# Will this change to a Trainium2 kernel pass its check?

The kernel runs 4 model parts in a row (aimv2, gmlpb, mamba370, rnnt) on the 8 cores of one Trainium2 chip. It is written with Tile and Bass and kept as a source tree under src/, which a build step joins into one file. The check builds it, runs it in the instruction-level simulator with the race detector on, and compares the outputs with a reference. The source before the change passes.

## The change

~~~diff
--- a/src/common/outputs.py
+++ b/src/common/outputs.py
@@ -28,11 +28,12 @@
         y1, y0 = gather(k, ("y1_all", 768, 512, _tokens(k["y1"], ABC)), ("y0_all", 768, 1024, _tokens(k["y0_0"], ABC)))
     rest, = gather(k, ("y0_rest", 512, 1024, _last(k["y0_1"])))
     return y1, y0, rest
-def store_early(k, y1, y0, rest):
+def store_early(k, y1, y0, rest, ahead):
     outs, mark = k.outs, k.nc.dram_tensor("mark", [2, 16], BF16)
     for f in range(2):
         after = k.nc.sync.dma_start(out=mark[f:f + 1, :], in_=k[f"recv5_{f}"][0:1, 0, 0:16])
     with k.tc.issue_after(after.ins):
+        ahead()
         store(k, outs[1], y1)
         store(k, outs[0][0:768, :], y0)
         store(k, outs[0][768:1280, :], rest)
--- a/src/mamba370/sequence.py
+++ b/src/mamba370/sequence.py
@@ -14,7 +14,7 @@
         p, mix = Project(k, s), Mix(k, s, bank[5:7])
         in_order(k, s)
         s.need(nc.sync, "in4")
-        k.stream.issue("mwo11")
+        k.stream.issue("mwo01")
         rows = biases(k, k.io[0])
         p.dense("3", bank[1])
         steps.sizes(k, s, bank[7])
--- a/src/rnnt/last.py
+++ b/src/rnnt/last.py
@@ -28,20 +28,20 @@
                 at["rows0"] = own.rows(k, 0, ready[1], k.bank[2])
                 k.pe.hold(nc.sync)
                 k.stream.issue("rdn1")
-            if i > 0:
+            if i > 1:
                 rest.take(2)
-            if i == 4:
+            if i == 5:
                 at["sums"] = k.pe.n
-            if i == 6:
+            if i == 7:
                 at["rows1"] = own.rows(k, 1, at["added"], k.bank[5])
             if i == 8:
                 mlp.early(k, k.dve.n)
         def after(i):
             if i == 0:
                 own.rows_out(k, 0, at["rows0"], k.bank[2])
-            if i == 5:
+            if i == 6:
                 at["added"] = own.add(k, 1, scale, (k.bank[3], k.bank[2]), at["sums"])[1]
-            if i == 6:
+            if i == 7:
                 own.rows_out(k, 1, at["rows1"], k.bank[5])
         end = loop.loop(k, driven, between, after)
         nc.scalar.preload_act_table_set(LN_EXP)
--- a/src/schedule.py
+++ b/src/schedule.py
@@ -3,6 +3,7 @@
 from src.aimv2.dense import dense
 from src.common import exchange, outputs
 from src.common.dims import ABC
+from src.common.section import section
 from src.gmlpb import loads as gmlpb_loads
 from src.gmlpb.dense_out import dense_out
 from src.gmlpb.spatial import spatial
@@ -21,6 +22,9 @@
         7, 0, 2, 10,
         13, 1, 11, 4,
         5, 6, 8, 9, 12]
+def prefetch(k, upto):
+    with section(k, f"prefetch_{upto}"):
+        k.stream.issue(upto)
 def run(k):
     attention(k)
     turn = "R e S t -> S e R t"
@@ -35,7 +39,7 @@
     early = outputs.gather_early(k, arrived)
     sequence(k)
     exchange.send(k, *[(k[f"recv5_{f}"][:], k[f"send5_{f}"][:], "R p S l -> S p R l") for f in range(2)])
-    outputs.store_early(k, *early)
+    outputs.store_early(k, *early, lambda: prefetch(k, "mwo11"))
     last(k)
     outputs.late(k)
 
~~~

## Review

The change moves the weight prefetch of mwo11 from the sequence section to the early store, and shifts rest, sums and rows steps in rnnt/last.py by one. Which lines of src name the stream, its issue calls, and the mwo tensors?

~~~text
$ grep -rnE 'stream|mwo|rdn1' src
src/main.py:5:from src.common.stream import Stream
src/main.py:25:    k.stream = Stream(k, schedule.LOADS, schedule.SLOT)
src/aimv2/down.py:7:        k.stream.ready(nc.tensor, f"down{n}{f // 8}")
src/aimv2/down.py:20:            k.stream.ready(nc.tensor, f"down{n}{f // 8}")
src/aimv2/down.py:29:            k.stream.release(f"down{n}{j}", k.pe, k.pe.n)
src/aimv2/project.py:11:            k.stream.ready(nc.tensor, f"wo{h // 4}")
src/aimv2/project.py:27:                k.stream.release(f"wo{j}", k.pe, c)
src/aimv2/dense.py:17:        k.stream.issue("wzv")
src/aimv2/dense.py:23:        k.stream.issue("wpg")
src/aimv2/dense.py:32:        k.stream.take(nc.vector)
src/aimv2/dense.py:41:                k.stream.issue(ISSUE[g])
src/aimv2/dense.py:56:        k.stream.issue("down11")
src/aimv2/attention.py:42:        k.stream.issue("up4")
src/aimv2/gate_up.py:20:            k.stream.ready(k.nc.tensor, name)
src/aimv2/gate_up.py:28:                k.stream.release(f"{m}{f // 4}", k.pe, k.pe.n)
src/aimv2/gate_up.py:30:                k.stream.release("gu5", k.pe, k.pe.n)
src/common/section.py:6:    k.stream.restart()
src/common/exchange.py:14:    with k.tc.collective(replica_groups=CORES, shared_outs=[s[0] for s in sets], sems=len(sets), stream="outputs", alternate_barrier_sems=True) as cc:
src/gmlpb/dense_in.py:28:        k.stream.ready(nc.tensor, name)
src/gmlpb/dense_in.py:60:                k.stream.ready(nc.tensor, name)
src/gmlpb/dense_in.py:67:        k.stream.release(f"win{j}", pe, pe.n)
src/gmlpb/dense_out.py:12:        k.stream.ready(nc.tensor, "wout0", "wout1")
src/gmlpb/dense_out.py:16:                k.stream.issue("rin1")
src/gmlpb/dense_out.py:25:            k.stream.release(f"wout{h}", pe, c)
src/gmlpb/position.py:8:        k.stream.ready(g, name)
src/gmlpb/position.py:14:            k.stream.release(name, k.pool, c)
src/gmlpb/spatial.py:21:                        k.stream.issue("wout1")
src/mamba370/sequence.py:17:        k.stream.issue("mwo11")
src/mamba370/sequence.py:68:        k.stream.release("wf", k.pe, k.pe.n)
src/mamba370/own.py:44:            k.stream.ready(nc.tensor, f"mwo{n}0", f"mwo{n}1")
src/mamba370/own.py:47:                w = k[f"mwo{n}{tile // 8}"][:, tile % 8, 128 * t:128 * t + 128]
src/mamba370/own.py:53:        k.stream.release(f"mwo{n}{h}", pe, pe.n)
src/mamba370/weights.py:11:    k.stream.ready(nc.vector, name)
src/mamba370/weights.py:19:    k.stream.release(name, dve, dve(last), last=part > 0)
src/mamba370/loads.py:12:W_OUT = [[(f"mwo{n}{h}", [128, 8, 512], _out(n, h)) for h in range(2)] for n in range(2)]
src/rnnt/drive.py:7:    k.stream.ready(nc.tensor, "rin0", "rin1")
src/rnnt/drive.py:18:        k.stream.release(f"rin{h}", pe, pe.n)
src/rnnt/last.py:30:                k.stream.issue("rdn1")
src/rnnt/loop.py:25:    k.stream.ready(k.nc.tensor, "rback0", "rback1")
src/rnnt/loop.py:69:        k.stream.release(f"rback{h}", pe, pe.n)
(44 lines in all)
~~~

The grep gave the stream's users: main.py line 25 builds Stream, own.py line 44 calls ready for the mwo tensors, section.py line 6 restarts the stream. How do issue, ready, release and restart work in stream.py?

~~~text
$ cat -n src/common/stream.py | sed -n '1,80p'
1	from src.common.arena import RING, SLOT, SLOTS
2	from src.common.lanes import Lane
3	from src.common.section import finished
4	class Stream:
5	    def __init__(self, k, loads, slots):
6	        self.k, self.loads, self.next = k, loads, 0
7	        self.lane = [Lane(k.tc, f"slot{s}") for s in range(SLOTS)]
8	        self.slot = {load[0]: s for load, s in zip(loads, slots, strict=True)}
9	        self.holder, self.freed = {}, set()
10	        self.credit, self.arrival = {}, {}
11	        k.lanes += self.lane
12	        k.loose |= set(self.lane)
13	    def restart(self):
14	        self.credit, self.arrival = {}, {}
15	    def take(self, engine):
16	        name, shape, _ = self.loads[self.next]
17	        s = self.slot[name]
18	        old = self.holder.get(s)
19	        assert old is None or old in self.freed, f"{name} would overwrite {old}, which is still in use"
20	        for lane, count in self.credit.pop(s, ()):
21	            lane.hold(engine, count)
22	        self.holder[s] = name
23	        self.next += 1
24	        return self.k.place(name, RING + SLOT * s, shape)
25	    def issue(self, upto):
26	        k = self.k
27	        while upto not in self.holder.values() or self.holder[self.slot[upto]] != upto:
28	            name, _, parts = self.loads[self.next]
29	            t, lane = self.take(k.nc.sync), self.lane[self.slot[name]]
30	            for where, src in parts(k):
31	                lane.dma(k.nc.sync.dma_start(out=t[where], in_=src))
32	            self.arrival[name] = lane.n
33	            finished(k, name, (lane, lane.n))
34	    def ready(self, engine, *names):
35	        for name in names:
36	            if name in self.arrival:
37	                self.lane[self.slot[name]].hold(engine, self.arrival[name])
38	    def release(self, name, lane, count, last=True):
39	        s = self.slot[name]
40	        arrived = [(self.lane[s], self.arrival[name])] if name in self.arrival else []
41	        finished(self.k, name, *arrived, (lane, count))
42	        if last:
43	            self.credit[s] = ((lane, count),)
44	            self.freed.add(name)
~~~

The same grep put the restart of the stream at line 6 of src/common/section.py, which the change now enters through prefetch in schedule.py. What does section do on entry and on exit?

~~~text
$ cat -n src/common/section.py | sed -n '1,40p'
1	from contextlib import contextmanager
2	@contextmanager
3	def section(k, name):
4	    for lane in k.lanes:
5	        lane.restart()
6	    k.stream.restart()
7	    k.used, k.early, done = {}, {}, {}
8	    with k.tc.tile_critical(name=name, done=done):
9	        yield
10	        ends = [(lane, lane.n) for lane in k.lanes if lane.n and lane not in k.loose]
11	        for tensor_name, tensor in k.used.items():
12	            for lane, count in k.early.get(tensor_name, ends):
13	                done.setdefault((lane.sem, count), []).append(tensor[:])
14	        for lane in k.lanes:
15	            if lane.n:
16	                done.setdefault((lane.sem, lane.n), [])
17	    k.used = None
18	def finished(k, names, *at):
19	    for n in [names] if isinstance(names, str) else names:
20	        k.early[n] = at
21	def behind(k):
22	    t = k["scrap"]
23	    k.dve(k.nc.vector.memset(t[0:1, 0:1], 0.0))
24	    k.act(k.nc.scalar.copy(t[32:33, 0:1], k["eps"][32:33, :]))
25	    if k.pool.n:
26	        k.pool.hold(k.nc.gpsimd)
27	        k.pool(k.nc.gpsimd.memset(t[64:65, 0:1], 0.0))
~~~

The diff shows prefetch added to schedule.py, and main.py line 25 takes LOADS and SLOT from there. What are the load order, the slots and the order of the sections in run?

~~~text
$ cat -n src/schedule.py | sed -n '1,60p'
1	from src.aimv2 import loads as aimv2_loads
2	from src.aimv2.attention import attention
3	from src.aimv2.dense import dense
4	from src.common import exchange, outputs
5	from src.common.dims import ABC
6	from src.gmlpb import loads as gmlpb_loads
7	from src.gmlpb.dense_out import dense_out
8	from src.gmlpb.spatial import spatial
9	from src.mamba370 import loads as mamba_loads
10	from src.mamba370.sequence import sequence
11	from src.rnnt.last import last
12	from src.rnnt import loads as rnnt_loads
13	LOADS = [*gmlpb_loads.POSITION, *aimv2_loads.FIRST, *mamba_loads.W_IN, *aimv2_loads.DOWN[0], *gmlpb_loads.W_IN, *aimv2_loads.DOWN[1][:2],
14	         *gmlpb_loads.W_OUT, aimv2_loads.DOWN[1][2], *rnnt_loads.GATES, *mamba_loads.W_OUT[0], *mamba_loads.W_OUT[1], *rnnt_loads.DENSE]
15	SLOT = [*range(14), 1,
16	        0, 2, 3,
17	        4, 5, 6,
18	        7, 0, 2,
19	        8, 9,
20	        10, 11, 12,
21	        7, 0, 2, 10,
22	        13, 1, 11, 4,
23	        5, 6, 8, 9, 12]
24	def run(k):
25	    attention(k)
26	    turn = "R e S t -> S e R t"
27	    exchange.send(k, (k["recv1a"][:], k["send1a"][:], turn), (k["recv1b"][:], k["send1b"][:], turn))
28	    dense(k)
29	    exchange.send(k, (k["recv2"][0:ABC], k["gvn"][:].rearrange("p (s f) -> p s f", s=8), "R t S f -> S t R f"))
30	    spatial(k)
31	    exchange.send(k, *[(k[f"recv3_{q}"][:], k[f"send3_{q}"][:], "R f S t -> S f R t") for q in range(2)])
32	    dense_out(k)
33	    exchange.send(k, (k["recv4"][:], k["send4"][:], "R p q l -> S p R q l"))
34	    arrived = k.nc.gpsimd.tensor_copy(k["scrap"][0:1, 0:1], k["recv4"][0:1, 0, 0, 0:1])
35	    early = outputs.gather_early(k, arrived)
36	    sequence(k)
37	    exchange.send(k, *[(k[f"recv5_{f}"][:], k[f"send5_{f}"][:], "R p S l -> S p R l") for f in range(2)])
38	    outputs.store_early(k, *early)
39	    last(k)
40	    outputs.late(k)
~~~

The diff moves steps in last.py: rest.take from i above 0 to i above 1, sums from 4 to 5, rows1 from 6 to 7. What does the whole of last.py do around them?

~~~text
$ cat -n src/rnnt/last.py | sed -n '1,70p'
1	from src.common.dims import LN_EXP, SIGMOID
2	from src.common.pe import Feed
3	from src.common.section import behind, finished, section
4	from src.mamba370 import own
5	from src.rnnt import loop, mlp
6	from src.rnnt.drive import drive
7	def last(k):
8	    nc = k.nc
9	    with section(k, "last"):
10	        nc.scalar.preload_act_table_set(LN_EXP)
11	        gained, squared = own.gains_out(k)
12	        k.dve.hold(nc.gpsimd, gained[1])
13	        padded = k.pool(nc.gpsimd.memset(k["trC"][:], 0.0))
14	        state = loop.first(k, k.bank[5])
15	        first = Feed(own.w_out(k, 0, gained, (k.bank[2], k.bank[7])))
16	        first.take(4)
17	        scale = own.sums(k, squared[1], k.bank[1])
18	        nc.scalar.preload_act_table_set(SIGMOID)
19	        first.drain()
20	        ready = own.add(k, 0, scale, (k.bank[2], k.bank[7]), k.pe.n)
21	        loop.early(k, state)
22	        driven = drive(k, ready)
23	        k.pool.hold(nc.vector, padded)
24	        rest = Feed(own.w_out(k, 1, gained, (k.bank[3], k.bank[2])))
25	        at = {}
26	        def between(i):
27	            if i == 0:
28	                at["rows0"] = own.rows(k, 0, ready[1], k.bank[2])
29	                k.pe.hold(nc.sync)
30	                k.stream.issue("rdn1")
31	            if i > 0:
32	                rest.take(2)
33	            if i == 4:
34	                at["sums"] = k.pe.n
35	            if i == 6:
36	                at["rows1"] = own.rows(k, 1, at["added"], k.bank[5])
37	            if i == 8:
38	                mlp.early(k, k.dve.n)
39	        def after(i):
40	            if i == 0:
41	                own.rows_out(k, 0, at["rows0"], k.bank[2])
42	            if i == 5:
43	                at["added"] = own.add(k, 1, scale, (k.bank[3], k.bank[2]), at["sums"])[1]
44	            if i == 6:
45	                own.rows_out(k, 1, at["rows1"], k.bank[5])
46	        end = loop.loop(k, driven, between, after)
47	        nc.scalar.preload_act_table_set(LN_EXP)
48	        end = mlp.mlp(k, end)
49	        finished(k, "y3", (k.dve, end))
50	        behind(k)
~~~

The grep showed that own.py lines 44 to 53 call ready for mwo tensors, read them and release them. Which functions there are called by last.py, and what do they wait for?

~~~text
$ cat -n src/mamba370/own.py | sed -n '1,80p'
1	from src.common.dims import AB, ACT, ALU, BF16
2	from src.common.pe import flip, flip_out, mm
3	from src.common.norms import rstd
4	from src.common.section import finished
5	from src.common.vectors import column
6	from src.mamba370.config import INNER
7	def norm_in(k, ready, bank):
8	    nc, dve, act, y, st = k.nc, k.dve, k.act, k["y1"], k["mstats"]
9	    dve.hold(nc.vector, ready)
10	    c = dve(nc.vector.scalar_tensor_tensor(k["mjunk"][:], y[0:AB, :], 1 / 512, y[0:AB, :], ALU.mult, ALU.mult, accum_out=st[0:AB, 0:1]))
11	    act.hold(nc.vector, rstd(k, st[0:AB, 1:2], st[0:AB, 0:1], [(dve, c)]))
12	    c = dve(nc.vector.tensor_scalar(k["hn"][:], y[0:AB, :], st[0:AB, 1:2], None, ALU.mult))
13	    dve.hold(nc.tensor, c)
14	    view, c = flip(k, bank, k["hn"][:], AB, 4)
15	    return flip_out(k, k["send4"][:], view, c)
16	def gains_out(k):
17	    nc, g = k.nc, column(k, "mamba370_g_o", 16).rearrange("p (c f) -> p f c", f=2)
18	    gained, squared = [], []
19	    for f in range(2):
20	        m = k[f"recv5_{f}"]
21	        gained.append(k.dve(nc.vector.tensor_tensor(k["mg"][:, f], m[:], g[:, f].unsqueeze(2).to_broadcast([128, 8, AB]), ALU.mult)))
22	        squared.append(k.act(nc.scalar.activation(k["sq"][:, f], m[:], ACT.Square)))
23	    return gained, squared
24	def turned(k, ready, bank):
25	    k.dve.hold(k.nc.tensor, ready)
26	    view, c = flip(k, bank, k["y1"][0:AB, :], AB, 4)
27	    k.pe.hold(k.nc.scalar, c)
28	    return k.act(k.nc.scalar.copy(k["y1T"][:], view))
29	def sums(k, squared, bank):
30	    nc, pe = k.nc, k.pe
31	    k.act.hold(nc.tensor, squared)
32	    for q in range(16):
33	        last = nc.tensor.matmul(bank[:, 0:AB], k["ones"][:], k["sq"][:, q // 8, q % 8, :], start=q == 0, stop=q == 15)
34	    c = pe(last)
35	    finished(k, "sq", (k.act, squared), (pe, c))
36	    return rstd(k, k["mrs"][:], bank[:, 0:AB], [(pe, c)], 1 / INNER)
37	def _pair(bank):
38	    return bank[:, 0:2 * AB].rearrange("p (t a) -> p t a", t=2)
39	def w_out(k, n, gained, banks):
40	    nc, pe = k.nc, k.pe
41	    for f in range(2):
42	        for t in range(4):
43	            k.dve.hold(nc.tensor, gained[f])
44	            k.stream.ready(nc.tensor, f"mwo{n}0", f"mwo{n}1")
45	            for c in range(8):
46	                tile = 2 * c + f
47	                w = k[f"mwo{n}{tile // 8}"][:, tile % 8, 128 * t:128 * t + 128]
48	                last = mm(k, _pair(banks[t // 2])[:, t % 2], w, k["mg"][:, f, c, :], f == t % 2 == c == 0, f == 1 and c == 7)
49	            if f:
50	                pe(last)
51	            yield
52	    for h in range(2):
53	        k.stream.release(f"mwo{n}{h}", pe, pe.n)
54	def add(k, n, scale, banks, count):
55	    nc, dve, done = k.nc, k.dve, []
56	    rs = k["mrs"][:].unsqueeze(1).to_broadcast([128, 2, AB])
57	    k.act.hold(nc.vector, scale)
58	    for h in range(2):
59	        part, tiles = k["mpart"][:, 2 * h:2 * h + 2], slice(2 * h, 2 * h + 2)
60	        k.pe.hold(nc.vector, count - 2 + 2 * h)
61	        dve(nc.vector.tensor_tensor(part, _pair(banks[h]), rs, ALU.mult))
62	        dve.hold(nc.vector)
63	        done.append(dve(nc.vector.tensor_tensor(k[f"y2T{n}"][:, tiles], part, k["y1T"][:, tiles], ALU.add)))
64	    return done
65	def rows(k, n, ready, bank):
66	    k.dve.hold(k.nc.tensor, ready)
67	    ps = bank[:].bitcast(BF16)
68	    for t in range(4):
69	        last = k.nc.tensor.transpose(ps[0:AB, 128 * t:128 * t + 128], k[f"y2T{n}"][:, t, :], k["ident"][:])
70	    return k.pe(last)
71	def rows_out(k, n, count, bank):
72	    k.pe.hold(k.nc.vector, count)
73	    finished(k, "y2", (k.dve, k.dve(k.nc.vector.tensor_copy(k["y2"][:, 512 * n:512 * n + 512], bank[:].bitcast(BF16)[0:AB, 0:512]))))
~~~

The lines read show that ready in stream.py waits only if the tensor was issued in the same section, and that slots 11 and 4 go to mwo10 and mwo11. Hazards to decide: lost wait on mwo10 and mwo11, their slots' earlier holders, lane semaphore counts, nesting in issue_after, banks 2, 3 and 5 in the loop. last.py passes between and after to loop.loop with banks that the loop may also use. When does loop.py call them, how often, and which banks and releases does it use?

~~~text
$ cat -n src/rnnt/loop.py | sed -n '1,80p'
1	from src.common.dims import ACT, ALU, SEQ, STEPS
2	from src.common.pe import flip, mm
3	R, N, Z = 4, 1, 6
4	BACK = ((R, 0), (N, 2), (Z, 1))
5	def _sums(bank):
6	    return bank[:, 0:4 * SEQ].rearrange("p (t b) -> p t b", t=4)
7	def _slot(t, i):
8	    return t[:, :, SEQ * i:SEQ * i + SEQ]
9	def _back(k, bank, gate, state, fresh):
10	    out = _sums(k.bank[bank])
11	    for t in range(4):
12	        for kt in range(4):
13	            last = mm(k, out[:, t], k[f"rback{kt // 2}"][:, kt % 2, gate, 128 * t:128 * t + 128], state[:, kt, :], fresh and t == kt == 0, kt == 3)
14	    return k.pe(last)
15	def _drive(k, bank, name, i, start=True):
16	    return mm(k, _sums(k.bank[bank]), k["ident"][:], _slot(k[f"drive_{name}"], i), start)
17	def first(k, bank):
18	    nc, dve = k.nc, k.dve
19	    view, c = flip(k, bank, k["h0"][:], SEQ, 4)
20	    k.pe.hold(nc.vector, c)
21	    dve(nc.vector.tensor_copy(k["h0T"][:], view))
22	    return dve(nc.vector.tensor_copy(k["state0"][:], view))
23	def early(k, ready):
24	    k.dve.hold(k.nc.tensor, ready)
25	    k.stream.ready(k.nc.tensor, "rback0", "rback1")
26	    return {bank: _back(k, bank, gate, k["h0T"], True) for bank, gate in BACK if bank != N}
27	def loop(k, driven, between, after):
28	    nc, pe, act, dve = k.nc, k.pe, k.act, k.dve
29	    rg, zg, ng, rn, rn2, gap, part = (k[n] for n in ("rg", "zg", "ng", "rn", "rn2", "gap", "part"))
30	    read, moved = {}, 0
31	    for i in range(STEPS):
32	        old, new = k[f"state{i % 2}"], k[f"state{1 - i % 2}"]
33	        state = _slot(k["trC"], i - 1) if i else k["h0T"]
34	        done = {}
35	        for bank, gate in BACK:
36	            name = {R: "r", Z: "z"}.get(bank)
37	            if name and i:
38	                act.hold(nc.tensor, read[bank])
39	                _drive(k, bank, name, i)
40	            dve.hold(nc.tensor, moved)
41	            if name and not i:
42	                dve.hold(nc.tensor, driven[name])
43	                done[bank] = pe(_drive(k, bank, name, 0, False))
44	            else:
45	                done[bank] = _back(k, bank, gate, state, not name)
46	        pe.hold(nc.scalar, done[R])
47	        read[R] = act(nc.scalar.activation(rg[:], _sums(k.bank[R]), ACT.Sigmoid))
48	        act.hold(nc.vector, read[R])
49	        pe.hold(nc.vector, done[N])
50	        dve(nc.vector.tensor_tensor(rn[:], rg[:], _sums(k.bank[N]), ALU.mult))
51	        dve.hold(nc.vector)
52	        c = dve(nc.vector.tensor_tensor(rn2[:], rn[:], _slot(k["drive_n"], i), ALU.add))
53	        dve.hold(nc.scalar, c)
54	        c = act(nc.scalar.activation(ng[:], rn2[:], ACT.Tanh))
55	        pe.hold(nc.scalar, done[Z])
56	        read[Z] = act(nc.scalar.activation(zg[:], _sums(k.bank[Z]), ACT.Sigmoid))
57	        act.hold(nc.vector, c)
58	        dve(nc.vector.tensor_tensor(gap[:], old[:], ng[:], ALU.subtract))
59	        act.hold(nc.vector, read[Z])
60	        dve.hold(nc.vector)
61	        dve(nc.vector.tensor_tensor(part[:], zg[:], gap[:], ALU.mult))
62	        dve.hold(nc.vector)
63	        moved = dve(nc.vector.tensor_tensor(_slot(k["trC"], i), ng[:], part[:], ALU.add))
64	        if i + 1 < STEPS:
65	            dve(nc.vector.tensor_tensor(new[:], ng[:], part[:], ALU.add))
66	        between(i)
67	        after(i)
68	    for h in range(2):
69	        k.stream.release(f"rback{h}", pe, pe.n)
70	    return moved
~~~

last.py calls mlp.early at step 8, directly after the moved rows1 step 7. What does mlp.early wait for, and which banks and tensors do it and mlp touch?

~~~text
$ cat -n src/rnnt/mlp.py | sed -n '1,80p'
1	from src.common.dims import ACT, ALU, SEQ, STEPS
2	from src.common.pe import mm, warm
3	from src.common.norms import rstd
4	from src.common.vectors import column
5	HALF = 30
6	EARLY = 8 * SEQ
7	def _input(k):
8	    return k.bank[7][:, 0:256].rearrange("p (j t) -> p j t", j=4)
9	def _trail(k, lo, hi, last):
10	    for j in range(4):
11	        for kt in range(4):
12	            out = mm(k, _input(k)[:, j, lo:hi], k["rwo"][:, kt, 128 * j:128 * j + 128], k["trC"][:, kt, lo:hi], False, last and kt == 3)
13	    return k.pe(out)
14	def early(k, ready):
15	    k.dve.hold(k.nc.tensor, ready)
16	    k.stream.ready(k.nc.tensor, "rwo")
17	    mm(k, _input(k), k["ident"][:], k["y2T0"][:], True)
18	    _trail(k, 0, EARLY, False)
19	def norm(k, c):
20	    nc, pe, act, dve = k.nc, k.pe, k.act, k.dve
21	    x, wide = _input(k), lambda t: t.unsqueeze(1).to_broadcast([128, 4, 64])
22	    bo = column(k, "rnnt_b_o", 4).unsqueeze(2).to_broadcast([128, 4, 64])
23	    warm(k, k.bank[3], 1)
24	    pe.hold(nc.vector, c)
25	    c = dve(nc.vector.tensor_tensor(k["rxb"][:], x, bo, ALU.add))
26	    dve(nc.vector.tensor_tensor(k["x3"][:], x, bo, ALU.add))
27	    dve.hold(nc.tensor, c)
28	    for j in range(4):
29	        last = nc.tensor.matmul(k.bank[1][:, 0:64], k["ones"][:], k["rxb"][:, j, :], start=j == 0, stop=j == 3)
30	    c = pe(last)
31	    warm(k, k.bank[3], 2)
32	    pe.hold(nc.vector, c)
33	    dve.hold(nc.vector)
34	    c = dve(nc.vector.scalar_tensor_tensor(k["xc"][:], wide(k.bank[1][:, 0:64]), -1 / 512, k["x3"][:], ALU.mult, ALU.add))
35	    dve.hold(nc.scalar, c)
36	    squared = act(nc.scalar.activation(k["xsq"][:], k["xc"][:], ACT.Square))
37	    low = dve(nc.vector.tensor_tensor(k["xlo"][:], k["x3"][:], k["rxb"][:], ALU.subtract))
38	    dve.hold(nc.vector, c)
39	    for j in range(4):
40	        gained = dve(nc.vector.tensor_scalar(k["xg"][:, j], k["xc"][:, j], column(k, "rnnt_g_m", 4)[:, j:j + 1], None, ALU.mult))
41	    act.hold(nc.tensor, squared)
42	    for j in range(4):
43	        last = nc.tensor.matmul(k.bank[0][:, 0:64], k["ones"][:], k["xsq"][:, j, :], start=j == 0, stop=j == 3)
44	    c = pe(last)
45	    act.hold(nc.vector, rstd(k, k["xrs"][:], k.bank[0][:, 0:64], [(pe, c)], 1 / 512))
46	    dve.hold(nc.tensor, low)
47	    for n, part in enumerate(("rxb", "xlo")):
48	        for h in range(2):
49	            for j in range(4):
50	                mm(k, k.bank[6][32 * j:32 * j + 32, 128 * h:128 * h + 128], k[part][:, j, HALF * h:HALF * h + 32], k["ident"][:], n == h == 0)
51	    warm(k, k.bank[3], 2)
52	    dve.hold(nc.vector, gained)
53	    g, b = k["xg"], column(k, "rnnt_b_m", 4)
54	    dve(nc.vector.tensor_tensor(g[:], g[:], wide(k["xrs"][:]), ALU.mult))
55	    dve.hold(nc.vector)
56	    for j in range(4):
57	        c = dve(nc.vector.tensor_scalar(k["rhT"][:, j], g[:, j], b[:, j:j + 1], None, ALU.add))
58	    return c
59	def up(k, ready):
60	    nc, pe, act, dve, bias = k.nc, k.pe, k.act, k.dve, column(k, "rnnt_b_mup", 16)
61	    k.stream.ready(nc.tensor, "rup0", "rup1", "rdn0", "rdn1")
62	    done = []
63	    for g in range(4):
64	        bank = k.bank[2 + g]
65	        for i in range(4):
66	            f = 4 * g + i
67	            for kt in range(4):
68	                dve.hold(nc.tensor, ready - 3 + kt)
69	                last = nc.tensor.matmul(bank[:, 64 * i:64 * i + 64], k[f"rup{f // 8}"][:, kt, 128 * (f % 8):128 * (f % 8) + 128], k["rhT"][:, kt], start=kt == 0, stop=kt == 3)
70	        c = pe(last)
71	        out = k["rhid"][:, 4 * g:4 * g + 4, :]
72	        if g % 2:
73	            pe.hold(nc.vector, c)
74	            dve.hold(nc.vector)
75	            dve(nc.vector.tensor_tensor(k["rtmp"][:], bank[:, 0:256].rearrange("p (i t) -> p i t", i=4), bias[:, 4 * g:4 * g + 4].unsqueeze(2).to_broadcast([128, 4, 64]), ALU.add))
76	            dve.hold(nc.vector)
77	            done.append((dve, dve(nc.vector.tensor_scalar(out, k["rtmp"][:], 0.0, None, ALU.max))))
78	        else:
79	            pe.hold(nc.scalar, c)
80	            for i in range(4):
~~~

loop.py calls between and after once per step at lines 66 and 67, and writes banks 4, 1 and 6; mlp.early waits for the vector count given by last.py. section.py line 8 opens tile_critical with a done map, and outputs.py uses issue_after. The rules of critical sections, of their semaphores and of issue_after are still open, and the docs may state them. Which pages and lines of docs name tile_critical or issue_after?

~~~text
$ grep -rnE 'tile_critical|issue_after' docs
(library or docs, not printed)
~~~

The grep pointed to lines 118 to 177 of docs/trainium-docs/programming-models/02-tile.md for critical sections. How does a section wait, what does done promise, and what happens to its semaphores?

~~~text
$ cat -n docs/trainium-docs/programming-models/02-tile.md | sed -n '114,190p'
(library or docs, not printed)
~~~

outputs.py opens the prefetch under issue_after, whose rule is on line 556 of 02-tile.md according to the grep. What does an issue_after block add to a section opened inside it?

~~~text
$ cat -n docs/trainium-docs/programming-models/02-tile.md | sed -n '550,562p'
(library or docs, not printed)
~~~

With done=, by 02-tile.md line 153, Tile lets a body instruction run only after prior uses of the tensors it touches, and by line 147 listed values are counted from where the section begins; by line 556 issue_after may leave a multi-engine section without an edge. last.py calls Feed.take and drain, and the shift delays the eight yields of w_out to steps 2 to 5, the release to the next take. How does Feed in pe.py behave at the end of the generator?

~~~text
$ cat -n src/common/pe.py | sed -n '1,60p'
1	from src.common.dims import ALU, BF16
2	def mm(k, out, lhsT, rhs, start, stop=False):
3	    return k.nc.tensor.matmul(out, lhsT, rhs, start=start, stop=stop, skip_group_check=True)
4	def flip(k, bank, src, n, tiles, width=128):
5	    step = 1024 // tiles
6	    ps = bank[:].bitcast(BF16).rearrange("p (t n) -> p t n", n=step)
7	    for t in range(tiles):
8	        last = k.nc.tensor.transpose(ps[0:width, t, 0:n], src[:, width * t:width * t + width], k["ident"][0:n, 0:n])
9	    return ps[0:width, :, 0:n], k.pe(last)
10	def flip_out(k, out, view, count, cols=None):
11	    k.pe.hold(k.nc.vector, count)
12	    if cols is None:
13	        return k.dve(k.nc.vector.tensor_copy(out, view))
14	    tiles = view.shape[1]
15	    for t in range(tiles):
16	        c = k.dve(k.nc.vector.tensor_scalar(out[:, t, :], view[:, t, :], cols[:, t:t + 1], cols[:, tiles + t:tiles + t + 1], ALU.mult, ALU.add))
17	    return c
18	class Feed:
19	    def __init__(self, *pieces):
20	        self.queue = list(pieces)
21	    def add(self, *pieces):
22	        self.queue += pieces
23	    def take(self, n=1):
24	        for i in range(n):
25	            while self.queue:
26	                try:
27	                    next(self.queue[0])
28	                    break
29	                except StopIteration:
30	                    self.queue.pop(0)
31	            else:
32	                return i
33	        return n
34	    def drain(self):
35	        while self.take():
36	            pass
37	def warm(k, bank, n, columns=512):
38	    for _ in range(n):
39	        last = k.nc.tensor.matmul(bank[:, 0:columns], k["ones"][:], k["ones"][:, 0:1].to_broadcast([128, columns]), start=True, stop=True)
40	    return k.pe(last)
~~~

pe.py lines 23 to 36 let the release run at the take after the eighth yield. Does the changed kernel pass on 8 cores?

## Verdict

1. The change loads mwo10 and mwo11 in a section of their own behind the recv5 marks instead of in mamba_sequence, and starts the second w_out one loop step later.
2. Lost wait on mwo10 and mwo11: stream.ready waited for neither before, since section.py line 6 clears arrival before last. finished in stream.py line 33 lists both under their slot count, so Tile orders PE's reads in last behind the loads.
3. Overwrite: SLOT puts mwo10 in slot 11 and mwo11 in slot 4. take (stream.py line 19) requires freed holders; by 02-tile.md line 154, tensors put on the same bytes by alloc_sbuf_tensor_at with differing names are kept in order at a section's edges.
4. Counts: prefetch restarts the lanes; by 02-tile.md line 157, a listed semaphore's count at entry is added to the wait_ge calls written in the body.
5. Queue: issue_after names the second mark, which reads recv5_1, so the section likely issues behind it. last depends on it, not the reverse. A cycle through the collective's queue was not excluded by printed lines, but is unlikely.
6. Shift: takes at i = 2 to 5 give eight yields; sums at 5, add after 6, rows1 between 7, rows_out after 7. The count minus 2 still covers t = 1. Bank 3 and bank 5 are reused in mlp only after PE's wait at i = 8 on the vector count.
7. The queue weighs most and likely comes out well.

Forecast: passes.

## The check

~~~text
tile_stack_aimv2_gmlpb_mamba370_rnnt.py: 49 modules, 2102 lines
Relative error of output 0 in the simulator: 3.362e-03
Relative error of output 1 in the simulator: 5.368e-03
Relative error of output 2 in the simulator: 7.170e-03
Relative error of output 3 in the simulator: 8.425e-03
1 passed
~~~

## What the pass rests on

The check passed with errors of 3.362e-03 to 8.425e-03 on outputs 0 to 3, so the suggested pass is confirmed, but not why. Line 33 of stream.py is the listing of mwo11 under its own slot count for the section exit. Does a kernel in which mwo11 is listed under slot 11's count alone still pass?

After the move, last has no wait of its own for mwo11: restart in section.py line 6 empties arrival, so ready in own.py line 44 adds nothing. The order rests on line 33 of stream.py, where finished lists mwo11 at 16 of slot 4. Listed at 16 of slot 11 instead, the count of mwo10's load in the same section, mwo11 looks finished when mwo10 has arrived. The PE matmuls of w_out(1) should then read mwo11 without any order to its DMA, and the race detector should report that pair.

~~~diff
--- a/src/common/stream.py
+++ b/src/common/stream.py
@@ -30,7 +30,7 @@
             for where, src in parts(k):
                 lane.dma(k.nc.sync.dma_start(out=t[where], in_=src))
             self.arrival[name] = lane.n
-            finished(k, name, (lane, lane.n))
+            finished(k, name, (self.lane[11], 16) if name == "mwo11" else (lane, lane.n))
     def ready(self, engine, *names):
         for name in names:
             if name in self.arrival:
~~~

A data race: the race detector likely raises RaceCondition between the DMA write of mwo11 on the sync queue and a PE matmul of w_out(1) that reads it; the build likely accepts the listing.

~~~text
tile_stack_aimv2_gmlpb_mamba370_rnnt.py: 49 modules, 2102 lines
E   concourse.bass_interp.WorkerRaceCondition: Worker process crashed during simulation: 1 (exit code 1), 2 (exit code 1), 3 (exit code 1), 4 (exit code 1), 5 (exit code 1), 6 (exit code 1), 7 (exit code 1), 8 (exit code 1)
E   Worker 1 raised bass_rust.RaceCondition: Single-core race (core 0)
E   READ(timed_kernel/mwo11_4173) without proper synchronization with prior op WRITE(timed_kernel/mwo11_4173) that updates slot4 to 48, but this READ only waited on slot4 >= 32. The prior op is SDMA packets on HWDGE queue of SP (qSPDynamicHW) engines 0,1,2,3,4,5,6,7,8,9,10,11,12,13,14,15 (#81 on engine 0).
E   Prior Instruction I-4174 :  SP DMACopy wait:S[DMAHOSTGEN0_88]>=32 out=[dt.bfloat16@timed_kernel/mwo11_4173_set:[[4096, 128], [512, 8], [1, 512]]] in=[dt.bfloat16@mamba370_w_o_set+1049088:[[1024, 128], [131072, 8], [1, 512]]] queue=qSPDynamicHW mode=Copy oob_is_err=True cce_op=AluOpType.bypass single_packet=False ant_dge_precooked=True  update:S[slot4]+=16 layer=timed_kernel
E   Current Instruction I-4626 :  PE Matmult out=[dt.float32@bank3_set:[[512, 128], [1, 64]]] in=[dt.bfloat16@timed_kernel/mg_4193_set+256:[[1024, 128], [1, 64]], dt.bfloat16@timed_kernel/mwo11_4173_set:[[4096, 128], [1, 128]]] start_tensor_calc=False stop_tensor_calc=False tile_size=(128, 128) tile_position=(0, 0)  layer=timed_kernel
E   Prior WRITE AP: PhysicalAccessPattern(ap=[[4096, 128], [512, 8], [1, 512]], offset=0, dtype=dt.bfloat16, dynamic_ap_info=None, memref='timed_kernel/mwo11_4173', memsetref='timed_kernel/mwo11_4173_set', shape_register=None, bass_ap=None)
E   Current READ AP: PhysicalAccessPattern(ap=[[4096, 128], [1, 128]], offset=0, dtype=dt.bfloat16, dynamic_ap_info=None, memref='timed_kernel/mwo11_4173', memsetref='timed_kernel/mwo11_4173_set', shape_register=None, bass_ap=None)
E   Shadow view of prior WRITE:366
E   Shadow view of current READ:709
E   Prior Instruction Traceback:
E     File "test_sim_stack_aimv2_gmlpb_mamba370_rnnt.py", line 1161, in test_tile_stack_aimv2_gmlpb_mamba370_rnnt
E       _rtest()
E     File "test_sim_stack_aimv2_gmlpb_mamba370_rnnt.py", line 867, in test_tile_stack_aimv2_gmlpb_mamba370_rnnt
E       _ret = tile_stack_aimv2_gmlpb_mamba370_rnnt_kernel(tc, ins, outs)
E     File "src/main.py:26, in tile_stack_aimv2_gmlpb_mamba370_rnnt_kernel
E       schedule__run(k)
E     File "src/schedule.py:42, in schedule__run
E       common_outputs__store_early(k, *early, lambda: schedule__prefetch(k, "mwo11"))
E     File "src/common/outputs.py:36, in common_outputs__store_early
E       ahead()
E     File "src/schedule.py:42, in <lambda>
E       common_outputs__store_early(k, *early, lambda: schedule__prefetch(k, "mwo11"))
E     File "src/schedule.py:27, in schedule__prefetch
E       k.stream.issue(upto)
E     File "src/common/stream.py:31, in issue
E       lane.dma(k.nc.sync.dma_start(out=t[where], in_=src))
E   Current Instruction Traceback:
E     File "test_sim_stack_aimv2_gmlpb_mamba370_rnnt.py", line 1161, in test_tile_stack_aimv2_gmlpb_mamba370_rnnt
E       _rtest()
E     File "test_sim_stack_aimv2_gmlpb_mamba370_rnnt.py", line 867, in test_tile_stack_aimv2_gmlpb_mamba370_rnnt
E       _ret = tile_stack_aimv2_gmlpb_mamba370_rnnt_kernel(tc, ins, outs)
E     File "src/main.py:26, in tile_stack_aimv2_gmlpb_mamba370_rnnt_kernel
E       schedule__run(k)
E     File "src/schedule.py:43, in schedule__run
E       rnnt_last__last(k)
E     File "src/rnnt/last.py:46, in rnnt_last__last
E       end = rnnt_loop__loop(k, driven, between, after)
E     File "src/rnnt/loop.py:66, in rnnt_loop__loop
E       between(i)
E     File "src/rnnt/last.py:32, in between
...
E     File "src/common/pe.py:3, in common_pe__mm
E       return k.nc.tensor.matmul(out, lhsT, rhs, start=start, stop=stop, skip_group_check=True)
E   caused by RuntimeError: in instruction I-4626: OpDebugInfo(OpDebugInfoData { op_name: None, tensorizer_id: None, filename: Some("tile_stack_aimv2_gmlpb_mamba370_rnnt.py"), lineno: Some(291), bass_funcname: Some("common_pe__mm"), kernel_name: Some("test_tile_stack_aimv2_gmlpb_mamba370_rnnt:timed_kernel"), 
E   (The other workers' errors are in this exception's `raised`, and on stderr.)
1 failed
~~~

## Why

In the changed kernel, mwo11 is loaded on the sync queue in the section prefetch_mwo11 and read by PE in last, where section.py line 6 has emptied arrival, so ready adds no wait. Line 33 of stream.py lists mwo11 under the count of its own semaphore, slot4. With mwo11 listed under slot11 instead, the run raised RaceCondition: the load updates slot4 to 48, and the PE matmul had waited on slot4 only for 32. That bears out this listing for mwo11; the runs do not isolate the listing of mwo10, the reuse of slots 4 and 11, the queue order or the shifted steps in rnnt/last.py. In these runs, mwo11, loaded in one section and read in a later one, held when listed under its own slot's count and raced when listed under another slot's.

Read before the verdict: src/common/stream.py:1-80, src/common/section.py:1-40, src/schedule.py:1-60, src/rnnt/last.py:1-70, src/mamba370/own.py:1-80, src/rnnt/loop.py:1-80, src/rnnt/mlp.py:1-80, docs/trainium-docs/programming-models/02-tile.md:114-190, docs/trainium-docs/programming-models/02-tile.md:550-562, src/common/pe.py:1-60.
